# Will this change to a Trainium2 kernel pass its check?

The kernel runs 3 model parts in a row (pythia1b, helium, granmoe) on the 8 cores of one Trainium2 chip. It is written with Tile and Bass and kept as a source tree under src/, which a build step joins into one file. The check builds it, runs it in the instruction-level simulator with the race detector on, and compares the outputs with a reference. The source before the change passes.

## The change

~~~diff
--- a/src/schedule.py
+++ b/src/schedule.py
@@ -82,6 +82,7 @@
         k.stream.run(s, helium_load.gate_up(k, 1))
         up.tiles(k, s, EARLY, (6, 7))
         rows.turn(k, s, p.own[LATE], p.rows[LATE], (0, 1))
+    rows.send(k, p.late_rows, p.rows[LATE])
     with Section(k) as s:
         down.tiles(k, s, EARLY, EVEN[:3])
         k.nc.scalar.preload_act_table(ACT.Sqrt)
@@ -112,42 +113,39 @@
     k.x.send(k.he.recv[:], k.he.part[:], rearrange="R p (S a) t -> S p R a t")
 def granmoe(k):
     p, he = k.py, k.he
-    rows.send(k, p.late_rows, p.rows[LATE])
     with Section(k) as s:
         down.tiles(k, s, EARLY, EVEN[4:])
     k.x.scatter_parts(p.recv[EARLY][0][:], p.part[EARLY][0][:])
     out = k.outs[0]
     rows.store(k, [ENG.SP], [(k.nc.sync, p.rows[LATE][:], out[192:384, 0:256]), (k.nc.sync, p.late_rows[:, :, 1:8], out[192:384, 256:])])
-    folding = helium_fold.steps(k)
     with Section(k) as s:
         keys.pairs(k, s, range(12))
-        down.tiles(k, s, EARLY, ODD[:5])
+        down.tiles(k, s, EARLY, ODD[:3])
+        *_, folded = helium_fold.steps(k)
+        down.tiles(k, s, EARLY, ODD[3:5])
         h, squared = granmoe_norm.rows(k, s)
         down.tiles(k, s, EARLY, ODD[5:6])
         root = granmoe_norm.root(k, s, squared)
         there = granmoe_project.emit(k, s, h, root)
-        next(folding)
-        folded = fold.tile(k, s, EARLY, 0)
-        new, marks = granmoe_project.turn(k, s, there)
-        next(folding), next(folding)
-        rows.turn(k, s, p.own[EARLY], p.rows[EARLY], (0,), folded)
+        rows.turn(k, s, he.own, he.rows, (0, 1), folded)
         down.tiles(k, s, EARLY, ODD[6:7])
-    rows.send(k, p.rows[EARLY], p.rows[EARLY], slice(0, 128))
+    rows.send(k, he.rows, he.rows)
     with Section(k) as s:
+        new, _ = granmoe_project.turn(k, s, there)
         down.tiles(k, s, EARLY, ODD[7:8])
     k.x.scatter_parts(p.recv[EARLY][1][:], p.part[EARLY][1][:])
     with Section(k) as s:
-        next(folding), next(folding), next(folding), next(folding)
         there = granmoe_scores.emit(k, s)
-        next(folding)
-        folded = next(folding)
-        warm.fill(k, s, 22)
+        folded = fold.tile(k, s, EARLY, 0)
+        warm.fill(k, s, 6)
+        rows.turn(k, s, p.own[EARLY], p.rows[EARLY], (0,), folded)
+    rows.send(k, p.rows[EARLY], p.rows[EARLY], slice(0, 128))
+    with Section(k) as s:
         there = granmoe_mix.turn(k, s, there)
-        rows.turn(k, s, he.own, he.rows, (0, 1), folded)
+        warm.fill(k, s, 5)
         there = granmoe_mix.values(k, s, there, new)
         warm.fill(k, s, 5)
         output.project(k, s, there)
-    rows.send(k, he.rows, he.rows)
     output.send(k)
 def ends(k):
     p = k.py
~~~

## Review

The diff moves rows.send of the late rows into an earlier function, and reorders helium_fold.steps, rows.turn and both later sends in granmoe of src/schedule.py. What do the first 80 lines of src/schedule.py look like before the change?

~~~text
$ cat -n src/schedule.py | sed -n '1,80p'
1	from src.common import rows, setup, warm
2	from src.common.exchange import Exchange
3	from src.common.kernel import Kernel
4	from src.common.names import ACT, ENG
5	from src.common.order import Section, wait
6	from src.granmoe import keys, load as granmoe_load, mix as granmoe_mix, norm as granmoe_norm, output, project as granmoe_project
7	from src.granmoe import rotation, scores as granmoe_scores
8	from src.granmoe.plan import Plan as GranmoePlan
9	from src.helium import down as helium_down, fold as helium_fold, gate, load as helium_load, norm as helium_norm
10	from src.helium.plan import Plan as HeliumPlan
11	from src.pythia1b import down, fold, load, mix, norm, project, scores, tables, up
12	from src.pythia1b.config import EARLY, LATE
13	from src.pythia1b.plan import Plan as PythiaPlan
14	EVEN, ODD = range(0, 16, 2), range(1, 16, 2)
15	def run(tc, ins, outs):
16	    k = Kernel(tc, ins, outs)
17	    setup.place(k)
18	    k.py, k.he, k.gr = PythiaPlan(k), HeliumPlan(k), GranmoePlan(k)
19	    targets = [*k.py.recv[LATE], *k.py.recv[EARLY], *k.py.y, k.he.last_recv, k.he.recv, k.gr.recv, k.he.rows, k.py.rows[EARLY]]
20	    with tc.manual_schedule():
21	        k.nc.gpsimd.memset(k.gr.recv[:], 0.0)
22	        k.x = Exchange(k, [t[:] for t in targets] + [k.py.late_rows[:, :, :, :]], 16)
23	        first_rows(k)
24	        attention_and_late_rows(k)
25	        late_exchange(k)
26	        helium(k)
27	        granmoe(k)
28	        ends(k)
29	        k.x.close()
30	    k.arena.close()
31	def first_rows(k):
32	    weights = load.weights(k)
33	    setup.early(k)
34	    with Section(k) as s:
35	        load.rows(k, s)
36	        k.stream.batch(s, k.small[0], k.vectors[0].loads(), k.nc.scalar)
37	        small = k.vectors[1].loads() + load.angles(k) + granmoe_load.angles(k)
38	        k.stream.batch(s, k.small[1], small[:4], k.nc.sync)
39	        k.stream.run(s, weights[:4])
40	        k.stream.batch(s, k.small[1], small[4:], k.nc.sync)
41	        s.frees((k.small[1], k.small[1].n), *(t for t, _, _ in small))
42	        k.stream.run(s, weights[4:])
43	        k.nc.scalar.preload_act_table(ACT.Sqrt)
44	        norm.emit(k, s)
45	    load.residual(k)
46	    project.emit(k)
47	    rotation.emit(k)
48	def attention_and_late_rows(k):
49	    p = k.py
50	    with Section(k) as s:
51	        k.stream.run(s, helium_load.gate_up(k, 0))
52	        scores.emit(k, s)
53	        up.tiles(k, s, LATE, (0, 1, 2))
54	        mix.turn(k, s, LATE)
55	        up.tiles(k, s, LATE, (3,))
56	        mix.values(k, s, LATE)
57	        up.tiles(k, s, LATE, (4,))
58	        mix.turn(k, s, EARLY)
59	        up.tiles(k, s, LATE, (5,))
60	        mix.values(k, s, EARLY)
61	        up.tiles(k, s, LATE, (6, 7))
62	        s.frees(k.mark["scores"], p.q, p.k)
63	    with Section(k) as s:
64	        tables.residual(k, s)
65	    for j, which in enumerate((EVEN, ODD)):
66	        with Section(k) as s:
67	            down.tiles(k, s, LATE, which)
68	        k.x.scatter_parts(p.recv[LATE][j][:], p.part[LATE][j][:])
69	def late_exchange(k):
70	    p = k.py
71	    with Section(k) as s:
72	        up.tiles(k, s, EARLY, (0, 1, 2))
73	        fold.tile(k, s, LATE, 0)
74	    k.x.gather_tiles(p.y[0][:], p.own[LATE][0][:])
75	    with Section(k) as s:
76	        up.tiles(k, s, EARLY, (3,))
77	        fold.tile(k, s, LATE, 1)
78	    k.x.gather_tiles(p.y[1][:], p.own[LATE][1][:])
79	    with Section(k) as s:
80	        up.tiles(k, s, EARLY, (4, 5))
~~~

Lines 1 to 80 show run order and the late exchange start. The schedule calls rows.turn, and the diff moves rows.turn and rows.send. Which engines, banks and waits do these functions in src/common/rows.py use?

~~~text
$ cat -n src/common/rows.py | sed -n '1,18p'
1	from src.common import evacuate, transpose
2	from src.common.names import P
3	Q = 96
4	def turn(k, s, own, rows, which, *marks):
5	    nc, n = k.nc, len(which)
6	    bank = k.banks.next(s)
7	    pairs = [(bank.b[0:Q, P * (n * t + i):P * (n * t + i + 1)], own[j][:, Q * t:Q * (t + 1)]) for t in range(2) for i, j in enumerate(which)]
8	    done = transpose.into(k, bank, pairs, P, *marks)
9	    out = rows[:, :, 0, P * which[0]:P * (which[-1] + 1)]
10	    there = evacuate.copy(k, nc.vector, bank, done, out, bank.b[0:Q, 0:2 * P * n].rearrange("p (t f) -> p t f", t=2))
11	    s.frees(done, *(own[j] for j in which))
12	    s.frees(there, rows)
13	def send(k, dst, src, cols=slice(0, 256)):
14	    k.x.send_home(dst[:, :, :, :], lambda r: [(dst[:, t, r, cols], src[:, t, 0, cols]) for t in range(2)])
15	def store(k, engines, stores):
16	    for _ in k.x.at_home(*engines):
17	        for queue, rows, out in stores:
18	            queue.dma_start(out=out.rearrange("(t p) n -> p t n", p=Q), in_=rows.rearrange("p t r f -> p t (r f)"))
~~~

The schedule wraps its work in Section objects and calls wait and frees. What order does src/common/order.py impose at the edges of a Section, and what do frees and marks do?

~~~text
$ cat -n src/common/order.py | sed -n '1,52p'
1	class Count:
2	    def __init__(self, tc, name):
3	        self.name, self.sem = name, tc.alloc_semaphore(name)
4	        self.n = 0
5	        self.entry = 0
6	        self.seen = {}
7	    def up(self, inst, after=None, by=1):
8	        if after is not None and after[1] > after[0].entry:
9	            inst.wait_op(after[0].sem, after[1] - after[0].entry, "sem-ge")
10	        inst.then_inc(self.sem, by)
11	        self.n += by
12	        return self, self.n
13	def wait(engine, *marks):
14	    for mark in marks:
15	        if mark is None:
16	            continue
17	        count, value = mark
18	        if value > count.entry and value > count.seen.get(engine, 0):
19	            engine.wait_ge(count.sem, value - count.entry)
20	            count.seen[engine] = value
21	class Section:
22	    def __init__(self, k):
23	        self.k, self.done, self.last, self.constants = k, {}, {}, {}
24	    def __enter__(self):
25	        for count in self.k.counts:
26	            count.entry = count.n
27	            count.seen = {}
28	        self.guard = self.k.tc.tile_critical(done=self.done)
29	        self.guard.__enter__()
30	        self.banks = {}
31	        self.k.section = self
32	        return self
33	    def frees(self, mark, *tensors):
34	        count, value = mark
35	        assert value > count.entry, "a mark from before this section"
36	        for t in tensors:
37	            before = self.last.get((t.name, count.name))
38	            self.last[t.name, count.name] = (count, max(value, before[1] if before else 0), t)
39	    def __exit__(self, *exc):
40	        if exc[0] is None:
41	            for bank in self.banks.values():
42	                if bank.free is not None and bank.free[1] > bank.free[0].entry:
43	                    self.frees(bank.free, bank.tensor)
44	            for count, value, t in self.last.values():
45	                self.done.setdefault((count.sem, value - count.entry), []).append(t[:])
46	            for count in self.k.counts:
47	                if count.n > count.entry:
48	                    self.done.setdefault((count.sem, count.n - count.entry), [])
49	            if self.done:
50	                self.done[next(iter(self.done))].extend(t[:] for t in self.constants.values())
51	            self.k.section = None
52	        return self.guard.__exit__(*exc)
~~~

The diff replaces a stepped generator by one starred assignment that runs helium_fold.steps to its end at once. What does src/helium/fold.py yield, and which tiles, banks and waits does each step use?

~~~text
$ cat -n src/helium/fold.py | sed -n '1,20p'
1	from src.common.names import ALU
2	from src.common.order import wait
3	from src.pythia1b.config import LATE
4	def steps(k):
5	    nc, p = k.nc, k.he
6	    def add(out, a, b, after=None):
7	        return k.dve.up(nc.vector.tensor_tensor(out=out, in0=a, in1=b, op=ALU.add), after=after)
8	    m = add(p.total[:], p.recv[:, 0], p.recv[:, 1])
9	    for r in range(2, 8):
10	        k.section.frees(m, p.recv, p.total)
11	        yield
12	        m = add(p.total[:], p.total[:], p.recv[:, r], m)
13	    for j in range(2):
14	        k.section.frees(m, p.recv, p.total)
15	        yield
16	        wait(nc.vector, m)
17	        res = k.py.own[LATE][j]
18	        there = add(p.own[j][:], p.total[:, j], res[:])
19	        k.section.frees(there, p.own[j], res, p.total)
20	    yield there
~~~

rows.turn takes its bank from k.banks.next. Are PSUM banks taken in rotation by call order in src/common/banks.py, so that the reordering would give another bank to a later user?

~~~text
$ cat -n src/common/banks.py | sed -n '1,20p'
1	from src.common.names import BF, F32, P
2	class Bank:
3	    def __init__(self, nc, i):
4	        self.tensor = nc.alloc_psum_tensor(f"bank{i}", [P, 512], F32)
5	        self.f = self.tensor[:]
6	        self.b = self.tensor[:].bitcast(BF)
7	        self.free = None
8	class Banks:
9	    def __init__(self, nc):
10	        self.ring = [Bank(nc, i) for i in range(8)]
11	        self.turn = 0
12	    def next(self, section):
13	        bank = self.ring[self.turn % 8]
14	        self.turn += 1
15	        section.banks[bank.tensor.name] = bank
16	        return bank
17	    def plain(self):
18	        bank = self.ring[self.turn % 8]
19	        self.turn += 1
20	        return bank
~~~

The diff moves granmoe_project.turn into a later Section. Does src/granmoe/project.py pass banks or marks from emit to turn across that edge?

~~~text
$ cat -n src/granmoe/project.py | sed -n '1,45p'
1	from src.common import matmul
2	from src.common.names import ALU
3	from src.common.order import wait
4	from src.granmoe.config import K, PAIRS, ROWS
5	def emit(k, s, h, root):
6	    nc, p = k.nc, k.gr
7	    bank = k.banks.next(s)
8	    for i, w in enumerate((p.w_q, p.w_kv)):
9	        done = matmul.group(k, bank, bank.f[:, ROWS * i:ROWS * (i + 1)], [(w[:, c, :], p.h[:, c, :]) for c in range(K)], h)
10	    wait(nc.vector, done, root)
11	    factors = p.root[:].unsqueeze(1).to_broadcast([128, 2, ROWS])
12	    bank.free = k.dve.up(nc.vector.tensor_tensor(out=p.qkv[:], in0=bank.f[:, 0:2 * ROWS].rearrange("p (i b) -> p i b", i=2), in1=factors, op=ALU.mult))
13	    s.frees(done, p.h, p.w_q, p.w_kv)
14	    s.frees(bank.free, p.root, p.qkv)
15	    return bank.free
16	def turn(k, s, there):
17	    nc, p = k.nc, k.gr
18	    bank = k.banks.next(s)
19	    wait(nc.tensor, bank.free, there)
20	    for g in range(2):
21	        nc.tensor.matmul(bank.f[:, ROWS * g:ROWS * (g + 1)], lhsT=p.rot[:, g, :], rhs=p.qkv[:, 0, :], start=True, stop=True)
22	    done = k.pe.up(nc.tensor.matmul(bank.f[:, 2 * ROWS:3 * ROWS], lhsT=p.rot[0:64, 2, :], rhs=p.qkv[0:64, 1, :], start=True, stop=True))
23	    vbank = k.banks.next(s)
24	    wait(nc.tensor, vbank.free)
25	    vdone = k.pe.up(nc.tensor.transpose(vbank.b[0:ROWS, 0:64], p.qkv[64:128, 1, :], k.use(k.ident)[64:128, 64:128]))
26	    wait(nc.scalar, vdone)
27	    vbank.free = k.act.up(nc.scalar.copy(out=p.vn[:], in_=vbank.b[0:ROWS, 0:64]))
28	    wait(nc.sync, vbank.free)
29	    new = k.stream.load(s, p.v[2], p.v[2][64:65, :, :], p.vn[:])
30	    copies = ((nc.vector, nc.vector.tensor_copy, k.dve), (nc.scalar, nc.scalar.copy, k.act))
31	    marks = []
32	    for d, (engine, copy, count) in enumerate(copies):
33	        r = slice(64 * d, 64 * d + 64)
34	        wait(engine, done, k.mark["qb0"])
35	        src = bank.f[r, 0:2 * ROWS].rearrange("p (g b d) -> p b g d", g=2, d=2)[:, :, :, d]
36	        count.up(copy(out=p.qb[r].rearrange("p (b c) -> p b c", c=52)[:, :, 2 * d:2 * d + 2], in_=src))
37	        src = bank.f[r, 2 * ROWS:3 * ROWS].rearrange("p (b d) -> p b d", d=2)[:, :, d]
38	        marks.append(count.up(copy(out=p.kt[r, :, 320], in_=src)))
39	        s.frees(marks[-1], p.qb, p.kt)
40	    bank.free = marks[1]
41	    s.frees(done, p.rot, p.qkv)
42	    s.frees(vdone, p.qkv)
43	    s.frees(vbank.free, p.vn)
44	    s.frees(new, p.vn)
45	    return new, marks
~~~

Banks come from a ring of eight by call order, in src/common/banks.py. The diff puts a Section edge between granmoe scores and mix.turn. Which marks, banks and tiles does src/granmoe/mix.py take from the earlier Section?

~~~text
$ cat -n src/granmoe/mix.py | sed -n '1,33p'
1	from src.common import evacuate, transpose
2	from src.common.names import P
3	from src.common.order import wait
4	from src.granmoe.config import PAIRS, ROWS
5	TILES = [(0, 128), (1, 128), (2, 65)]
6	def turn(k, s, there):
7	    nc, p = k.nc, k.gr
8	    bank = k.banks.next(s)
9	    pairs = [(bank.b[0:n, 48 * j:48 * j + 48], p.p[:, P * j:P * j + n]) for j, n in TILES]
10	    done = transpose.into(k, bank, pairs, 48, there)
11	    evacuate.copy(k, nc.vector, bank, done, p.pt[:, 0:2, :], bank.b[:, 0:96])
12	    there = evacuate.copy(k, nc.vector, bank, done, p.pt[0:65, 2, :], bank.b[0:65, 96:144])
13	    s.frees(done, p.p)
14	    s.frees(there, p.pt)
15	    return there
16	def values(k, s, there, new):
17	    nc, p = k.nc, k.gr
18	    bank = k.banks.next(s)
19	    wait(nc.tensor, bank.free, there, new)
20	    for i in range(PAIRS):
21	        for j, n in TILES:
22	            v = p.v[j][0:n, 2 * i:2 * i + 2, :].rearrange("p b e -> p (b e)")
23	            inst = nc.tensor.matmul(bank.f[:, 4 * i:4 * i + 4], lhsT=v, rhs=p.pt[0:n, j, 4 * i:4 * i + 4], start=j == 0, stop=j == 2)
24	    done = k.pe.up(inst)
25	    wait(nc.vector, done, k.mark["mix0"])
26	    for d in range(2):
27	        r = slice(64 * d, 64 * d + 64)
28	        src = bank.f[r, 0:48].rearrange("p (i d g) -> p g i d", d=2, g=2)[:, :, :, d]
29	        there = k.dve.up(nc.vector.tensor_copy(out=p.mix[r].rearrange("p g (i d) -> p g i d", d=2)[:, :, :, d], in_=src))
30	    bank.free = there
31	    s.frees(done, p.pt, *p.v)
32	    s.frees(there, p.mix)
33	    return there
~~~

Section exit hands Tile a done table built from frees and from the banks in self.banks. What does src/granmoe/scores.py return for mix.turn, and with which marks on its tiles and bank?

~~~text
$ cat -n src/granmoe/scores.py | sed -n '1,11p'
1	from src.common import matmul, softmax
2	from src.granmoe.config import KEYS, PAIRS
3	def emit(k, s, *marks):
4	    p = k.gr
5	    bank = k.banks.next(s)
6	    out = bank.f[0:48, 0:KEYS]
7	    done = matmul.group(k, bank, out, [(p.qb[:, 48 * i:48 * i + 48], p.kt[:, i, :]) for i in range(PAIRS)], *marks)
8	    there = softmax.rows(k, bank, done, out, p.p[:], p.soft)
9	    s.frees(done, p.qb, p.kt)
10	    s.frees(there, p.p, p.soft)
11	    return there
~~~

The diff calls fold.tile for the EARLY half in a Section after the second scatter_parts. Which bank, receive tile and marks does src/pythia1b/fold.py use?

~~~text
$ cat -n src/pythia1b/fold.py | sed -n '1,11p'
1	from src.common import evacuate, fold
2	from src.pythia1b.config import HALF, columns
3	def tile(k, s, half, j):
4	    p = k.py
5	    bank = k.banks.next(s)
6	    recv, out = p.recv[half][j], p.own[half][j]
7	    done = fold.parts(k, bank, bank.f[:, 0:HALF], [recv[:, r, :] for r in range(8)])
8	    there = evacuate.add_tensor(k, bank, done, out[:], bank.f[:, 0:HALF], p.xct[:, j, columns(half)], p.bias[:, j:j + 1])
9	    s.frees(done, recv)
10	    s.frees(there, out, p.bias, p.xct)
11	    return there
~~~

The diff changes warm.fill counts from 22 to 6 and adds a fill of 5. Which bank does src/common/warm.py write, and with which mark or wait?

~~~text
$ cat -n src/common/warm.py | sed -n '1,9p'
1	from src.common.names import P
2	from src.common.order import wait
3	def fill(k, s, n):
4	    bank = k.banks.next(s)
5	    ident = k.use(k.ident)[:]
6	    wait(k.nc.tensor, bank.free)
7	    for _ in range(n):
8	        inst = k.nc.tensor.matmul(bank.f[:, 0:P], lhsT=ident, rhs=ident, start=True, stop=True)
9	    bank.free = k.pe.up(inst)
~~~

The project lines call k.stream.load for v[2] and free vn but not v[2] themselves. Which count, queue and frees does src/common/stream.py give to that load?

~~~text
$ cat -n src/common/stream.py | sed -n '1,24p'
1	from src.common.order import Count, wait
2	LANES = 8
3	class Stream:
4	    def __init__(self, k):
5	        self.nc = k.nc
6	        self.lanes = [Count(k.tc, f"lane{i}") for i in range(LANES)]
7	        self.last = [None] * LANES
8	        self.turn = 0
9	    def load(self, s, tensor, dst, src, queue=None):
10	        i = self.turn % LANES
11	        self.turn += 1
12	        queue = queue or self.nc.sync
13	        wait(queue, self.last[i])
14	        self.last[i] = self.lanes[i].up(queue.dma_start(out=dst, in_=src), by=16)
15	        s.frees(self.last[i], tensor)
16	        return self.last[i]
17	    def batch(self, s, count, loads, queue):
18	        for _, dst, src in loads:
19	            mark = count.up(queue.dma_start(out=dst, in_=src), by=16)
20	        s.frees(mark, *(tensor for tensor, _, _ in loads))
21	        return mark
22	    def run(self, s, loads):
23	        for tensor, dst, src in loads:
24	            self.load(s, tensor, dst, src)
~~~

The banks lines show that a ring turn counts every call of next. Does src/pythia1b/down.py take one bank per tile?

~~~text
$ cat -n src/pythia1b/down.py | sed -n '1,20p'
1	from src.common import evacuate, matmul
2	from src.common.names import P
3	from src.pythia1b.config import FF_TILES, HALF, HEAD_TILES
4	def tile(k, s, half, d):
5	    nc, p = k.nc, k.py
6	    bank = k.banks.next(s)
7	    cols = slice(d * P, (d + 1) * P)
8	    pairs = [(p.w_o[:, m, cols], p.mix[half][:, m, :]) for m in range(HEAD_TILES)]
9	    pairs += [(p.w_down[f // 2][:, f % 2, cols], p.hid[half][f][:]) for f in range(FF_TILES)]
10	    done = matmul.group(k, bank, bank.f[:, 0:HALF], pairs)
11	    engine = nc.scalar if d // 2 % 2 else nc.vector
12	    there = evacuate.copy(k, engine, bank, done, p.part[half][d % 2][:, d // 2, :], bank.f[:, 0:HALF])
13	    s.frees(there, p.part[half][d % 2])
14	    k.mark["down"] = there
15	    return done
16	def tiles(k, s, half, which):
17	    p = k.py
18	    for d in which:
19	        done = tile(k, s, half, d)
20	    s.frees(done, p.w_o, *p.w_down, p.mix[half], *p.hid[half])
~~~

No opened line closes Tile's own entry waits. Does the check confirm that the reordering passes?

## Verdict

1. The change sends late_rows before helium, finishes the helium fold and its row send first, and moves project.turn, the EARLY fold and mix.turn across Section edges.
2. Marks from an earlier Section are skipped (order.py line 18). The done table must order instead: project.py lines 14 and 39 free qkv, qb and kt, stream.py line 15 frees v[2], scores.py line 10 frees p.
3. PSUM: helium/fold.py takes no bank. Counting from project.turn's first bank: vbank, down, scores, fold, warm, rows.turn, mix.turn, then the fill of 5 reuses the first. Its free is the ACT mark alone (project.py line 40), though DVE reads it too. scores needs qb and kt, freed by both marks, before the fill on PE, so this closes if Tile's entry waits hold.
4. The fold chain keeps its marks (fold.py lines 8 to 20), and own[LATE] was ready earlier.
5. Heaviest risk: step 3. Tile's entry waits were not read and stay open; they likely hold.

Forecast: passes.

## The check

~~~text
tile_stack_pythia1b_helium_granmoe.py: 49 modules, 1356 lines
Relative error of output 0 in the simulator: 4.121e-03
Relative error of output 1 in the simulator: 4.896e-03
Relative error of output 2 in the simulator: 4.998e-03
1 passed
~~~

## What the pass rests on

The check passed, with three relative errors of about 0.4 to 0.5 percent. In the moved EARLY turn the transposes follow fold.tile and a fill of 6, with folded as their mark. Where in the region small were own00 and the other tiles placed?

~~~text
$ grep -rnE '"small"' src
src/common/arena.py:6:    "small": 12288,
src/pythia1b/plan.py:37:        self.own = [[a("small", 6144 + 768 * (1 - h) + 384 * j, f"own{h}{j}", [P, HALF], BF, (5, 11)) for j in range(2)] for h in range(2)]
src/pythia1b/plan.py:38:        self.rows = [a("early", 49152, "rows0", [Q, 2, 8, 256], BF, (10, 11)), a("small", 8448, "rows1", [Q, 2, 1, 256], BF, (6, 11))]
src/granmoe/plan.py:29:        self.recv = a("small", 3072, "g_recv", [P, 8, 192], BF, (0, 11))
src/helium/plan.py:14:        self.acc = a("small", 9472, "h_acc", [P, 2, ROWS], F32, (8, 8))
src/helium/plan.py:15:        self.sums = a("small", 11008, "h_sums", [P, ROWS], BF, (8, 8))
src/helium/plan.py:21:        self.last = a("small", 11520, "last_part", [P, 8, 24], BF, (9, 10))
src/helium/plan.py:22:        self.last_recv = a("small", 0, "last_recv", [P, 8, 8, 24], BF, (0, 10))
src/helium/plan.py:23:        self.own = [a("small", 7680 + 384 * j, f"h_own{j}", [P, ROWS], BF, (10, 11)) for j in range(2)]
~~~

The matmul helper stands behind fold.parts, scores and project.emit. Which waits does src/common/matmul.py put on PE?

~~~text
$ cat -n src/common/matmul.py | sed -n '1,8p'
1	from src.common.order import wait
2	def group(k, bank, out, pairs, *marks):
3	    nc = k.nc
4	    wait(nc.tensor, bank.free, *marks)
5	    last = len(pairs) - 1
6	    for i, (left, right) in enumerate(pairs):
7	        inst = nc.tensor.matmul(out, lhsT=left, rhs=right, start=i == 0, stop=i == last)
8	    return k.pe.up(inst)
~~~

Line 4 of the listing of src/common/matmul.py shows that matmul.group waits on bank.free and its marks. What do lines 114 to 160 of the changed src/schedule.py show between fold.tile and the turn of rows[EARLY], and does the turn line occur once?

~~~text
$ cat -n src/schedule.py | sed -n '114,160p'
114	def granmoe(k):
115	    p, he = k.py, k.he
116	    with Section(k) as s:
117	        down.tiles(k, s, EARLY, EVEN[4:])
118	    k.x.scatter_parts(p.recv[EARLY][0][:], p.part[EARLY][0][:])
119	    out = k.outs[0]
120	    rows.store(k, [ENG.SP], [(k.nc.sync, p.rows[LATE][:], out[192:384, 0:256]), (k.nc.sync, p.late_rows[:, :, 1:8], out[192:384, 256:])])
121	    with Section(k) as s:
122	        keys.pairs(k, s, range(12))
123	        down.tiles(k, s, EARLY, ODD[:3])
124	        *_, folded = helium_fold.steps(k)
125	        down.tiles(k, s, EARLY, ODD[3:5])
126	        h, squared = granmoe_norm.rows(k, s)
127	        down.tiles(k, s, EARLY, ODD[5:6])
128	        root = granmoe_norm.root(k, s, squared)
129	        there = granmoe_project.emit(k, s, h, root)
130	        rows.turn(k, s, he.own, he.rows, (0, 1), folded)
131	        down.tiles(k, s, EARLY, ODD[6:7])
132	    rows.send(k, he.rows, he.rows)
133	    with Section(k) as s:
134	        new, _ = granmoe_project.turn(k, s, there)
135	        down.tiles(k, s, EARLY, ODD[7:8])
136	    k.x.scatter_parts(p.recv[EARLY][1][:], p.part[EARLY][1][:])
137	    with Section(k) as s:
138	        there = granmoe_scores.emit(k, s)
139	        folded = fold.tile(k, s, EARLY, 0)
140	        warm.fill(k, s, 6)
141	        rows.turn(k, s, p.own[EARLY], p.rows[EARLY], (0,), folded)
142	    rows.send(k, p.rows[EARLY], p.rows[EARLY], slice(0, 128))
143	    with Section(k) as s:
144	        there = granmoe_mix.turn(k, s, there)
145	        warm.fill(k, s, 5)
146	        there = granmoe_mix.values(k, s, there, new)
147	        warm.fill(k, s, 5)
148	        output.project(k, s, there)
149	    output.send(k)
150	def ends(k):
151	    p = k.py
152	    with Section(k) as s:
153	        folded = fold.tile(k, s, EARLY, 1)
154	        rows.turn(k, s, p.own[EARLY], p.rows[EARLY], (1,), folded)
155	    rows.send(k, p.rows[EARLY], p.rows[EARLY], slice(128, 256))
156	    with Section(k) as s:
157	        warm.fill(k, s, 12)
158	        output.finish(k, s)
159	    k.nc.scalar.dma_start(out=k.outs[2][:, :], in_=k.gr.rows[:])
160	    rows.store(k, [ENG.SP, ENG.Activation], [(k.nc.sync, k.he.rows[:], k.outs[1][:, :]), (k.nc.scalar, p.rows[EARLY][:], k.outs[0][0:192, :])])
~~~

Line 141 occurs once and stands after the fold of line 139 and the fill of line 140. The plans put own00 at small 6912. Does the run still pass when the moved turn no longer waits for folded?

In src/schedule.py line 141 the mark folded makes PE wait, before it transposes own[EARLY][0], for the DVE add in fold.tile that writes that tile. Both stand in one Section, so no Section edge orders them. The change leaves a fill of 6 matmuls on PE between fold and turn. The same DVE queue first holds the softmax of scores.emit, which waits for an ACT Exp. Without the mark, PE should reach the transposes first and read own00 at small 6912 before anything has written it.

~~~diff
--- a/src/schedule.py
+++ b/src/schedule.py
@@ -138,7 +138,7 @@
         there = granmoe_scores.emit(k, s)
         folded = fold.tile(k, s, EARLY, 0)
         warm.fill(k, s, 6)
-        rows.turn(k, s, p.own[EARLY], p.rows[EARLY], (0,), folded)
+        rows.turn(k, s, p.own[EARLY], p.rows[EARLY], (0,))
     rows.send(k, p.rows[EARLY], p.rows[EARLY], slice(0, 128))
     with Section(k) as s:
         there = granmoe_mix.turn(k, s, there)
~~~

The kernel should build, then the run should fail with a bad read: an uninitialized read of own00 by the PE transposes, likely on several workers. A RaceCondition report on own00 is the less likely form.

~~~text
tile_stack_pythia1b_helium_granmoe.py: 49 modules, 1356 lines
E   concourse.bass_interp.WorkerRaceCondition: Worker process crashed during simulation: 2 (exit code 1), 3 (exit code 1), 4 (exit code 1), 8 (exit code 1)
E   Worker 2 raised bass_rust.RaceCondition: Single-core race (core 1)
E   READ(timed_kernel/own00_169) without proper synchronization with prior op WRITE(timed_kernel/own00_169) which is DVE instruction #199, but this READ is only synchronized with DVE instructions through #195.
E   Prior Instruction I-3055 : DVE TensorScalarPtr wait:S[act]>=85 out=[dt.bfloat16@timed_kernel/own00_169_set:[[192, 128], [1, 192]]] in=[dt.float32@bank0_set:[[512, 128], [1, 192]], dt.float32@timed_kernel/bias_od_124_set:[[2, 128], [1, 1]], dt.bfloat16@timed_kernel/xct_128_set:[[768, 128], [1, 192]]] op0=AluOpType.add reverse0=False op1=AluOpType.add reverse1=False apply_transpose=False is_tensor_scalar_addr=False is_scalar_tensor_tensor=True is_tensor_tensor_scan=False negate_second_output=False  update:S[dve]++1 layer=timed_kernel
E   Current Instruction I-3062 :  PE Matmult out=[dt.bfloat16@bank2_set:[[1024, 96], [1, 128]]] in=[dt.bfloat16@timed_kernel/ident_94_set:[[128, 128], [1, 128]], dt.bfloat16@timed_kernel/own00_169_set:[[192, 128], [1, 96]]] start_tensor_calc=True stop_tensor_calc=True is_transpose=True tile_size=(128, 128) tile_position=(0, 0)  layer=timed_kernel
E   Prior WRITE AP: PhysicalAccessPattern(ap=[[192, 128], [1, 192]], offset=0, dtype=dt.bfloat16, dynamic_ap_info=None, memref='timed_kernel/own00_169', memsetref='timed_kernel/own00_169_set', shape_register=None, bass_ap=None)
E   Current READ AP: PhysicalAccessPattern(ap=[[192, 128], [1, 96]], offset=0, dtype=dt.bfloat16, dynamic_ap_info=None, memref='timed_kernel/own00_169', memsetref='timed_kernel/own00_169_set', shape_register=None, bass_ap=None)
E   Shadow view of prior WRITE:1541
E   Shadow view of current READ:1542
E   Prior Instruction Traceback:
E     File "test_sim_stack_pythia1b_helium_granmoe.py", line 1161, in test_tile_stack_pythia1b_helium_granmoe
E       _rtest()
E     File "test_sim_stack_pythia1b_helium_granmoe.py", line 867, in test_tile_stack_pythia1b_helium_granmoe
E       _ret = tile_stack_pythia1b_helium_granmoe_kernel(tc, ins, outs)
E     File "src/main.py:15, in tile_stack_pythia1b_helium_granmoe_kernel
E       schedule__run(tc, ins, outs)
E     File "src/schedule.py:27, in schedule__run
E       schedule__granmoe(k)
E     File "src/schedule.py:139, in schedule__granmoe
E       folded = pythia1b_fold__tile(k, s, pythia1b_config__EARLY, 0)
E     File "src/pythia1b/fold.py:8, in pythia1b_fold__tile
E       there = common_evacuate__add_tensor(k, bank, done, out[:], bank.f[:, 0:pythia1b_config__HALF], p.xct[:, j, pythia1b_config__columns(half)], p.bias[:, j:j + 1])
E     File "src/common/evacuate.py:23, in common_evacuate__add_tensor
E       inst = nc.vector.scalar_tensor_tensor(out=out, in0=in_, scalar=column, in1=other, op0=common_names__ALU.add, op1=common_names__ALU.add)
E   Current Instruction Traceback:
E     File "test_sim_stack_pythia1b_helium_granmoe.py", line 1161, in test_tile_stack_pythia1b_helium_granmoe
E       _rtest()
E     File "test_sim_stack_pythia1b_helium_granmoe.py", line 867, in test_tile_stack_pythia1b_helium_granmoe
E       _ret = tile_stack_pythia1b_helium_granmoe_kernel(tc, ins, outs)
E     File "src/main.py:15, in tile_stack_pythia1b_helium_granmoe_kernel
E       schedule__run(tc, ins, outs)
E     File "src/schedule.py:27, in schedule__run
E       schedule__granmoe(k)
E     File "src/schedule.py:141, in schedule__granmoe
E       common_rows__turn(k, s, p.own[pythia1b_config__EARLY], p.rows[pythia1b_config__EARLY], (0,))
E     File "src/common/rows.py:8, in common_rows__turn
E       done = common_transpose__into(k, bank, pairs, common_names__P, *marks)
E     File "src/common/transpose.py:6, in common_transpose__into
E       inst = nc.tensor.transpose(out, in_, k.use(k.ident)[0:rows, 0:rows])
E   caused by RuntimeError: in instruction I-3062: OpDebugInfo(OpDebugInfoData { op_name: None, tensorizer_id: None, filename: Some("tile_stack_pythia1b_helium_granmoe.py"), lineno: Some(225), bass_funcname: Some("common_transpose__into"), kernel_name: Some("test_tile_stack_pythia1b_helium_granmoe:timed_kernel"), 
E   (The other workers' errors are in this exception's `raised`, and on stderr.)
1 failed
~~~

## Why

In the changed src/schedule.py, fold.tile (line 139) and rows.turn (line 141) share one Section, and the mark folded makes PE wait on the dve semaphore before transposing own[EARLY][0]. With the mark the changed kernel passed; without it, worker 2 raised RaceCondition: its read of own00 was synchronized with DVE only through #195, while the write was #199. This isolates that mark alone; the runs do not isolate the bank order, the Section edges or the moved sends.

The verdict was right, but the try's forecast slipped in expecting PE to read own00 before anything wrote it: worker 2's report names the DVE write as the prior operation.

In these runs, the turn of own[EARLY][0] held with the fold's mark passed to it inside their shared Section, and failed with that mark removed.

Read before the verdict: src/schedule.py:1-80, src/common/rows.py:1-18, src/common/order.py:1-52, src/helium/fold.py:1-20, src/common/banks.py:1-20, src/granmoe/project.py:1-45, src/granmoe/mix.py:1-33, src/granmoe/scores.py:1-11, src/pythia1b/fold.py:1-11, src/common/warm.py:1-9, src/common/stream.py:1-24, src/pythia1b/down.py:1-20.
